# Will this change to a Trainium2 kernel pass its check?

The kernel runs 3 model parts in a row (nomic, lumina, bloom560) on the 8 cores of one Trainium2 chip. It is written with Tile and Bass and kept as a source tree under src/, which a build step joins into one file. The check builds it, runs it in the instruction-level simulator with the race detector on, and compares the outputs with a reference. The source before the change passes.

## The change

~~~diff
--- a/src/common/attn.py
+++ b/src/common/attn.py
@@ -10,17 +10,18 @@
         self.bank, self.free = k.bank, k.free
         self.s_turn = self.t_turn = 0
         self.maxed, self.exped, self.pt_free, self.negm_free = {}, {}, {}, {}
+        self.scores = {i: self.score_steps(i) for i in range(len(items))}
     def score_steps(self, i):
         h, t0, t1 = self.items[i]
         pe, dve = self.l.pe, self.l.dve
         nk = self.kt * 128
         part, negm = self.b["part"][i % 2], self.b["negm"][i % 2]
         chunks = [(c, min(512, nk - c)) for c in range(0, nk, 512)]
-        for t in range(t0, t1):
-            for j, (c, w) in enumerate(chunks):
+        for j, (c, w) in enumerate(chunks):
+            for t in range(t0, t1):
                 bank = self.s_turn % 3
                 self.s_turn += 1
-                pe.wait(self.free[bank])
+                pe.wait(self.free[bank], *(ticket for tile in (t, *range(c // 128, (c + w) // 128)) for ticket in self.k.t["heads"][tile]))
                 done = pe.tick(self.nc.tensor.matmul(self.bank(bank)[:, 0:w], self.b["qT"][:, h, t * 128 : t * 128 + 128], self.b["kT"][:, h, c : c + w], start=True, stop=True))
                 dve.wait(done)
                 self.free[bank] = dve.tick(self.nc.vector.tensor_reduce(part[:, t - t0, j : j + 1], self.bank(bank)[:, 0:w], X, MAX))
@@ -67,10 +68,13 @@
         mixed = self.free[bank] = dve.tick(self.nc.vector.tensor_tensor(self.mix(h, t0, t1), out[:, :, 0:64], recip[:, 0:n].unsqueeze(2).to_broadcast([128, n, 64]), MUL))
         yield
         self.finish(self.items[i], mixed)
+    def start(self, i, n):
+        for _ in range(n):
+            next(self.scores[i])
     def run(self, ready):
         n, pe = len(self.items), self.l.pe
         pe.wait(*ready)
-        for _ in self.score_steps(0):
+        for _ in self.scores[0]:
             warm(self.k, 5, 1)
         scores = self.begin_scores(1)
         self.max_rows(0)
@@ -93,7 +97,7 @@
         for _ in self.value_steps(n - 1):
             pass
     def begin_scores(self, i):
-        scores = self.score_steps(i) if i < len(self.items) else iter(())
+        scores = self.scores.get(i, iter(()))
         for _ in range(3):
             next(scores, None)
         return scores
--- a/src/lumina/attend.py
+++ b/src/lumina/attend.py
@@ -1,9 +1,9 @@
 from src.common.attn import Attention
 from src.lumina.config import ITEMS, KT
-def run(k):
+def attention(k):
     first, last = k.at("l_mixA"), k.at("l_mixB")
     mix = lambda h, t0, t1: first[:, t0:t1, 64 * h : 64 * h + 64] if h < 2 else last[:, t0:t1, :]
     before = [i for i in ITEMS if i[0] < 2][-1]
-    finish = lambda item, mixed: k.section.finish(k.pool, [first], mixed) if item == before else None
-    Attention(k, "l", ITEMS, KT, mix, finish).run([*k.t["heads"], k.t["zeroed"]])
+    finish = lambda item, mixed: k.section.finish(k.dve, [first], mixed) if item == before else None
+    return Attention(k, "l", ITEMS, KT, mix, finish)
 
--- a/src/lumina/qkv.py
+++ b/src/lumina/qkv.py
@@ -35,14 +35,18 @@
         [done, scale, k.t.get(f"l_rot_free{i}"), pool.now], nc.gpsimd.tensor_tensor, rot[:], a[:], rs[:].unsqueeze(2).to_broadcast([128, 6, 64]), MUL)
 def transpose_heads(k, t):
     i = t % 2
-    k.t[f"l_rot_free{i}"], k.t["heads"] = heads.transpose(k, k.at(f"l_rot{i}"), True, t, 4 + i, k.t[f"l_rot{t}"])
-def run(k, arrived):
+    k.t[f"l_rot_free{i}"], k.t["heads"][t] = heads.transpose(k, k.at(f"l_rot{i}"), True, t, 4 + i, k.t[f"l_rot{t}"])
+def run(k, arrived, attention):
+    k.t["heads"] = {}
     k.pe.wait(k.t["l_w"], k.t["l_bias"], k.t["l_ones"])
     for t in range(KT + 2):
         if t < KT:
             project_tile(k, t)
             if t == 0:
                 arrived()
+        if t == KT + 1:
+            attention.start(0, 2)
+            attention.start(1, 1)
         if t > 1:
             transpose_heads(k, t - 2)
         if t < KT:
--- a/src/nomic/attend.py
+++ b/src/nomic/attend.py
@@ -1,10 +1,10 @@
 from src.common.attn import Attention
 from src.common.names import BF
 from src.nomic.config import HEADS, ITEMS, KT
-def run(k):
+def attention(k):
     mix = lambda h, t0, t1: k.at("n_mix")[:, t0:t1, 64 * h : 64 * h + 64]
     finish = lambda item, mixed: pack(k, range(*item[1:]), mixed) if item[0] == HEADS - 1 else None
-    Attention(k, "n", ITEMS, KT, mix, finish).run([*k.t["heads"], k.t["ones"], k.t["zeroed"]])
+    return Attention(k, "n", ITEMS, KT, mix, finish)
 def pack(k, tiles, ready):
     nc, pe, dve = k.nc, k.pe, k.dve
     send = k.at("n_send")[:].rearrange("p s (u j) -> p u s j", u=2)
--- a/src/nomic/qkv.py
+++ b/src/nomic/qkv.py
@@ -45,8 +45,7 @@
     k.t[f"n_rot{t}"] = k.t[f"n_raw_free{i}"] = done
 def transpose_heads(k, t):
     i = t % 2
-    k.t[f"n_rot_free{i}"], done = heads.transpose(k, k.at(f"n_rot{i}"), t < QT, t, 6 + i, k.t[f"n_rot{t}"])
-    k.t["heads"] = done
+    k.t[f"n_rot_free{i}"], k.t["heads"][t] = heads.transpose(k, k.at(f"n_rot{i}"), t < QT, t, 6 + i, k.t[f"n_rot{t}"])
 def transpose_own(k):
     nc, pe, act = k.nc, k.pe, k.act
     own, ownT = k.at("n_own"), k.at("n_ownT")
@@ -59,6 +58,7 @@
         k.free[b] = act.do([pe.tick(inst)], nc.scalar.copy, ownT[:, :, i * 80 : i * 80 + 80], ps)
 def run(k, first, last):
     nc, dve, turned = k.nc, k.dve, 0
+    k.t["heads"] = {}
     for t in range(KT + 1):
         while turned < min(t + 1 + AHEAD[min(t, len(AHEAD) - 1)], KT):
             transpose_x(k, turned)
--- a/src/schedule.py
+++ b/src/schedule.py
@@ -28,8 +28,9 @@
         k.stream.feed()
         l_inputs.load(k)
         warm(k, 7, 10)
-        qkv.run(k, lambda: mod.silu(k, 6), lambda: consts.table(k, 4))
-        attend.run(k)
+        attention = attend.attention(k)
+        qkv.run(k, lambda: mod.silu(k, 6), lambda: (consts.table(k, 4), attention.start(0, 2)))
+        attention.run([k.t["ones"], k.t["zeroed"]])
     ex.send("n_mix", k.at("n_send")[:])
     with section(k, "modulation"):
         mod.product(k, 5)
@@ -49,15 +50,16 @@
         cache.keys(k, 0)
     store_own_y0(k)
 def lumina(k, ex):
-    with section(k, "lumina_qkv"):
-        l_qkv.run(k, lambda: k.stream.go("b_qk", k.pe.now))
-    ex.send_to_first("y0", k.at("n_y0")[:].rearrange("p h c -> p (h c)"), lambda: store_y0(k, ex))
-    ex.next_group()
     with section(k, "lumina_attention", k.dve):
+        attention = l_attend.attention(k)
+        l_qkv.run(k, lambda: k.stream.go("b_qk", k.pe.now), attention)
+        k.section.finish(k.pool, [k.at("l_zs"), k.at("l_w")], k.pe.now)
         setup.load(k)
         setup.constants(k)
         cache.load_values(k)
-        l_attend.run(k)
+        attention.run([k.t["zeroed"]])
+    ex.send_to_first("y0", k.at("n_y0")[:].rearrange("p h c -> p (h c)"), lambda: store_y0(k, ex))
+    ex.next_group()
     ex.send("mixA", k.at("l_mixA")[:])
     ex.send("mixB", k.at("l_mixB")[:])
     with section(k, "lumina_oproj"):
~~~

## Review

The diff makes Attention build its score generators early and replaces one wait on the heads tickets by waits per tile. This look reads src/common/attn.py, named in the first hunk, to see which banks, tickets and engines score_steps and run use. Which PSUM banks and which free dictionary do the score matmuls take?

~~~text
$ cat -n src/common/attn.py | sed -n '1,80p'
1	from src.common.names import EXP, MAX, MUL, X
2	from src.common.warm import warm
3	class Attention:
4	    def __init__(self, k, prefix, items, kt, mix, finish):
5	        self.items, self.mix, self.finish = items, mix, finish
6	        self.nc, self.k, self.l, self.kt = k.nc, k, k, kt
7	        self.b = {n: k.at(n) for n in ("qT", "kT", "v")}
8	        for n in ("part", "negm", "recip", f"{prefix}_pT"):
9	            self.b[n[-2:] if n[-2:] == "pT" else n] = [k.at(f"{n}{i}") for i in range(2)]
10	        self.bank, self.free = k.bank, k.free
11	        self.s_turn = self.t_turn = 0
12	        self.maxed, self.exped, self.pt_free, self.negm_free = {}, {}, {}, {}
13	    def score_steps(self, i):
14	        h, t0, t1 = self.items[i]
15	        pe, dve = self.l.pe, self.l.dve
16	        nk = self.kt * 128
17	        part, negm = self.b["part"][i % 2], self.b["negm"][i % 2]
18	        chunks = [(c, min(512, nk - c)) for c in range(0, nk, 512)]
19	        for t in range(t0, t1):
20	            for j, (c, w) in enumerate(chunks):
21	                bank = self.s_turn % 3
22	                self.s_turn += 1
23	                pe.wait(self.free[bank])
24	                done = pe.tick(self.nc.tensor.matmul(self.bank(bank)[:, 0:w], self.b["qT"][:, h, t * 128 : t * 128 + 128], self.b["kT"][:, h, c : c + w], start=True, stop=True))
25	                dve.wait(done)
26	                self.free[bank] = dve.tick(self.nc.vector.tensor_reduce(part[:, t - t0, j : j + 1], self.bank(bank)[:, 0:w], X, MAX))
27	                yield
28	        dve.wait(dve.now, self.negm_free.get(i % 2))
29	        self.maxed[i] = dve.tick(self.nc.vector.tensor_reduce(negm[:, 0 : t1 - t0], part[:, 0 : t1 - t0, 0 : len(chunks)], X, MAX, negate=True))
30	    def max_rows(self, i):
31	        h, t0, t1 = self.items[i]
32	        pe, act = self.l.pe, self.l.act
33	        bank = 3 + self.t_turn % 3
34	        self.t_turn += 1
35	        pe.wait(self.free[bank], self.maxed[i])
36	        for t in range(t0, t1):
37	            done = pe.tick(self.nc.tensor.matmul(self.bank(bank)[64:65, (t - t0) * 128 : (t - t0) * 128 + 128], self.b["negm"][i % 2][:, t - t0 : t - t0 + 1], self.k.ident, start=True, stop=True))
38	        self.negm_free[i % 2] = done
39	        act.wait(done)
40	        self.free[bank] = self.rows = act.tick(self.nc.scalar.copy(self.b["qT"][64:65, h, t0 * 128 : t1 * 128], self.bank(bank)[64:65, 0 : (t1 - t0) * 128]))
41	    def exp_step(self, i, b):
42	        h, t0, t1 = self.items[i]
43	        pe, act = self.l.pe, self.l.act
44	        w = (t1 - t0) * 128
45	        bank = 3 + self.t_turn % 3
46	        self.t_turn += 1
47	        pe.wait(self.free[bank])
48	        done = pe.tick(self.nc.tensor.matmul(self.bank(bank)[:, 0:w], self.b["kT"][:, h, b * 128 : b * 128 + 128], self.b["qT"][:, h, t0 * 128 : t1 * 128], start=True, stop=True))
49	        act.wait(done, self.pt_free.get(i % 2) if b == 0 else None)
50	        self.exped[i] = self.free[bank] = act.tick(self.nc.scalar.activation(self.b["pT"][i % 2][:, b, 0:w], self.bank(bank)[:, 0:w], EXP, scale=0.125))
51	    def value_steps(self, i):
52	        h, t0, t1 = self.items[i]
53	        pe, dve, n = self.l.pe, self.l.dve, t1 - t0
54	        bank = 6 + i % 2
55	        out = self.bank(bank)[:, 0 : n * 65].rearrange("p (t e) -> p t e", t=n)
56	        pe.wait(self.free[bank], self.exped[i])
57	        for t in range(n):
58	            for b in range(self.kt):
59	                inst = self.nc.tensor.matmul(out[:, t, :], self.b["pT"][i % 2][:, b, t * 128 : t * 128 + 128], self.b["v"][:, b, h, :], start=b == 0, stop=b == self.kt - 1)
60	            if t == n - 1:
61	                self.pt_free[i % 2] = done = pe.tick(inst)
62	            yield
63	        recip = self.b["recip"][i % 2]
64	        dve.wait(done)
65	        got = dve.tick(self.nc.vector.reciprocal(recip[:, 0:n], out[:, :, 64]))
66	        dve.wait(got)
67	        mixed = self.free[bank] = dve.tick(self.nc.vector.tensor_tensor(self.mix(h, t0, t1), out[:, :, 0:64], recip[:, 0:n].unsqueeze(2).to_broadcast([128, n, 64]), MUL))
68	        yield
69	        self.finish(self.items[i], mixed)
70	    def run(self, ready):
71	        n, pe = len(self.items), self.l.pe
72	        pe.wait(*ready)
73	        for _ in self.score_steps(0):
74	            warm(self.k, 5, 1)
75	        scores = self.begin_scores(1)
76	        self.max_rows(0)
77	        for i in range(n):
78	            values = self.value_steps(i - 1) if i else iter(())
79	            pe.wait(self.rows)
80	            for b in range(self.kt):
~~~

Scores go to banks 0 to 2, guarded by self.free, read every row of qT and kT, and the reductions write part. In the diff, the waits on zeroed and ones stay in run, after start has issued matmuls. This look follows those tickets and heads, with the names qT, kT, v, part, negm, recip and mix, over src. Who sets zeroed, ones and heads, and on which engine?

~~~text
$ grep -rnE '"zeroed"|"ones"|"heads"|"l_ones"|"n_ones"|"(qT|kT|v)"|"(part|negm|recip)|_mix[AB]?"' src
src/bloom/plan.py:14:        ("b_pT", (128, 4, 32), BF), ("b_half", (128, 16), F32), ("b_mix", (128, 16), BF), ("b_x1", f, F32), ("b_xb", f, BF),
src/bloom/attend.py:79:        k.free[1] = dve.do([moved], nc.vector.tensor_tensor, k.at("b_mix")[rows, :], o[rows, :, 2 * h + h], half[rows, :], ADD)
src/schedule.py:33:    ex.send("n_mix", k.at("n_send")[:])
src/schedule.py:61:    ex.send("mixA", k.at("l_mixA")[:])
src/schedule.py:62:    ex.send("mixB", k.at("l_mixB")[:])
src/schedule.py:103:    ffn_part(k, 2, bloom, after(6, l_ffn.rows(k, 1)), behind=lambda: k.stream.open(BEHIND_H2, k.pe.now), drain=bloom, sent="b_mix")
src/schedule.py:104:    ex.send("b_mix", k.at("b_mix")[:])
src/common/core.py:24:        return self.at("ones")[:]
src/common/attn.py:7:        self.b = {n: k.at(n) for n in ("qT", "kT", "v")}
src/common/attn.py:8:        for n in ("part", "negm", "recip", f"{prefix}_pT"):
src/common/attn.py:17:        part, negm = self.b["part"][i % 2], self.b["negm"][i % 2]
src/common/attn.py:24:                done = pe.tick(self.nc.tensor.matmul(self.bank(bank)[:, 0:w], self.b["qT"][:, h, t * 128 : t * 128 + 128], self.b["kT"][:, h, c : c + w], start=True, stop=True))
src/common/attn.py:37:            done = pe.tick(self.nc.tensor.matmul(self.bank(bank)[64:65, (t - t0) * 128 : (t - t0) * 128 + 128], self.b["negm"][i % 2][:, t - t0 : t - t0 + 1], self.k.ident, start=True, stop=True))
src/common/attn.py:40:        self.free[bank] = self.rows = act.tick(self.nc.scalar.copy(self.b["qT"][64:65, h, t0 * 128 : t1 * 128], self.bank(bank)[64:65, 0 : (t1 - t0) * 128]))
src/common/attn.py:48:        done = pe.tick(self.nc.tensor.matmul(self.bank(bank)[:, 0:w], self.b["kT"][:, h, b * 128 : b * 128 + 128], self.b["qT"][:, h, t0 * 128 : t1 * 128], start=True, stop=True))
src/common/attn.py:59:                inst = self.nc.tensor.matmul(out[:, t, :], self.b["pT"][i % 2][:, b, t * 128 : t * 128 + 128], self.b["v"][:, b, h, :], start=b == 0, stop=b == self.kt - 1)
src/common/attn.py:63:        recip = self.b["recip"][i % 2]
src/common/consts.py:17:    pool.tick(nc.gpsimd.memset(k.at("ones")[:], 1.0))
src/common/plan.py:10:    const = pack(0, ("ident", (128, 128), BF), ("ones", (128, 128), BF), ("rows", (128, 128), BF), ("table", (128, 128), F32), ("eps", (128, 3), F32))
src/common/plan.py:17:        end(folded), *((n, (128, 8, 128), BF) for n in ("b_x16s", "b_px", "b_parts")), ("b_every", (128, 8, 16), BF), ("l_mixA", (128, 8, 128), BF), ("l_mixB", (128, 8, 64), BF),
src/common/plan.py:21:        max(end(recv1), end(recv2)), ("qT", (128, 3, 1024), BF), ("kT", (128, 3, 1280), BF), ("v", (128, 10, 3, 65), BF),
src/common/plan.py:22:        *((f"{n}{i}", s, t) for i in range(2) for n, s, t in (("part", (128, 4, 3), F32), ("negm", (128, 4), BF), ("recip", (128, 4), F32))),
src/common/plan.py:28:    second = lumina.work(heads["qT"].at, end(heads))
src/common/plan.py:41:    rows = {f"l_rows{q}": Buffer({**over, **recv2}[n].at, [PARTS[q][1], 1536], BF) for q, n in ((1, "l_mixA"), (4, "l_rows0"))}
src/common/exchange.py:10:    {"mod": ("l_mod", GATHER), "n_mix": ("n_recv", SCATTER), "z": ("l_zs", GATHER), "y0": ("y0_rows", FIRST)},
src/common/exchange.py:13:    {"b_mix": ("b_every", GATHER), "b_parts": ("b_parts", GATHER), **{f"sum{q}": (f"l_sum{q}", SCATTER) for q in range(2, 5)},
src/common/heads.py:3:    dve.do([], nc.vector.memset, k.at("qT")[64:128, :, :], 0.0)
src/common/heads.py:4:    zeroed = dve.do([], nc.vector.memset, k.at("kT")[64:128, :, :], 0.0)
src/common/heads.py:5:    pool.do([zeroed, pool.now], nc.gpsimd.memset, k.at("kT")[64:65, :, :], 1.0)
src/common/heads.py:6:    k.t["ones"] = pool.do([pool.now], nc.gpsimd.memset, k.at("v")[:, :, :, 64:65], 1.0)
src/common/heads.py:7:    k.t["zeroed"] = zeroed
src/common/heads.py:9:    k.t["zeroed"] = k.pool.do([k.pe.now, k.pool.now], k.nc.gpsimd.memset, k.at("qT")[64:65, :, :], 0.0)
src/common/heads.py:17:        copies = ((k.at("kT")[0:64, :, cols], ps[0:64]), (k.at("qT")[0:64, :, cols], ps[64:128]))
src/common/heads.py:21:        copies = ((k.at("kT")[0:64, 0::2, cols], ps[0:64, 0:2]), (k.at("kT")[0:64, 1, cols], ps[64:128, 0]))
src/nomic/plan.py:11:    attn = pack(end(keep), ("n_mix", (128, QT, 192), BF), ("n_send", (96, 8, OWN), BF), ("n_pT0", (128, KT, 384), BF), ("n_pT1", (128, KT, 384), BF))
src/nomic/attend.py:5:    mix = lambda h, t0, t1: k.at("n_mix")[:, t0:t1, 64 * h : 64 * h + 64]
src/nomic/attend.py:7:    Attention(k, "n", ITEMS, KT, mix, finish).run([*k.t["heads"], k.t["ones"], k.t["zeroed"]])
src/nomic/attend.py:17:            inst = nc.tensor.transpose(ps[:, u, :], k.at("n_mix")[:, t, u * 96 : u * 96 + 96], k.ident)
src/nomic/qkv.py:36:    v = act.tick(nc.scalar.copy(k.at("v")[:, t, :, 0:64], both[:, 192:384].rearrange("p (h e) -> p h e", h=HEADS)))
src/nomic/qkv.py:49:    k.t["heads"] = done
(50 lines in all)
~~~

Scores go to banks 0 to 2 behind self.free, and start would issue them inside qkv.run. This look reads the nomic qkv loop. At which tile t does the callback last run against transpose_heads, and which banks does the loop use?

~~~text
$ cat -n src/nomic/qkv.py | sed -n '1,80p'
1	from src.common import heads
2	from src.common.names import BF, MUL
3	from src.common.rotary import rotate
4	from src.nomic.config import HEADS, KB, KT, QT
5	AHEAD = (1, 1, 2, 2, 3)
6	def transpose_x(k, t):
7	    nc, pe = k.nc, k.pe
8	    x, xT = k.at("n_x0" if t < 5 else "n_x1"), k.at("n_xT")
9	    b = 4 + t % 2
10	    ps = k.bank(b, BF)[:, 0 : KB * 128].rearrange("p (b c) -> p b c", b=KB)
11	    pe.wait(k.t["n_x"][t], k.free[b])
12	    for i in range(KB):
13	        inst = nc.tensor.transpose(ps[:, i, :], x[:, t % 5, i::KB], k.ident)
14	    done = pe.tick(inst)
15	    lane, copy = (k.act, nc.scalar.copy) if t % 3 == 2 else (k.dve, nc.vector.tensor_copy)
16	    lane.wait(done)
17	    k.free[b] = k.t[f"n_xT{t}"] = lane.tick(copy(xT[:, :, t * 128 : t * 128 + 128], ps))
18	def project_tile(k, t):
19	    nc, pe, act = k.nc, k.pe, k.act
20	    b0, w = 2 * (t % 2), k.at("n_w")
21	    both = k.bank(b0, n=2)
22	    pe.wait(k.t[f"n_xT{t}"], k.free[b0], k.free[b0 + 1])
23	    for i in range(KB):
24	        lhsT = k.at("n_xT")[:, i, t * 128 : t * 128 + 128]
25	        inst = nc.tensor.matmul(both[:, 0:384], lhsT, w[:, 0:2, i, :], start=i == 0, stop=i == KB - 1)
26	        if t < QT:
27	            inst = nc.tensor.matmul(both[:, 512:704], lhsT, w[:, 2, i, :], start=i == 0, stop=i == KB - 1)
28	    done = pe.tick(inst)
29	    raw, i = k.at(f"n_raw{t % 2}"), t % 2
30	    act.wait(done, k.t.get(f"n_raw_free{i}"))
31	    if t < QT:
32	        src = both.rearrange("p (n c) -> p n c", n=2)[:, :, 0:192].rearrange("p n (h e) -> p n h e", e=64)
33	        k.t[f"n_raw{t}"] = act.tick(nc.scalar.copy(raw[:].rearrange("p (h n) e -> p n h e", n=2), src))
34	    else:
35	        k.t[f"n_raw{t}"] = act.tick(nc.scalar.copy(raw[:, 0:3, :], both[:, 0:192].rearrange("p (h e) -> p h e", e=64)))
36	    v = act.tick(nc.scalar.copy(k.at("v")[:, t, :, 0:64], both[:, 192:384].rearrange("p (h e) -> p h e", h=HEADS)))
37	    k.free[b0] = k.free[b0 + 1] = v
38	def rotate_tile(k, t):
39	    i, n = t % 2, 2 if t < QT else 1
40	    raw, b, rot = (k.at(f"n_{name}{i}")[:, 0 : 3 * n, :].rearrange("p (h n) e -> p h n e", n=n) for name in ("raw", "rb", "rot"))
41	    cos = k.at("n_cos")[:, t, :].unsqueeze(1).unsqueeze(1).to_broadcast([128, 3 * n, 2, 32])
42	    sin = k.at("n_sin")[:, t, :, :].rearrange("p two i -> p (two i)").unsqueeze(1).unsqueeze(1).to_broadcast([128, 3, n, 64])
43	    k.dve.wait(k.t.get(f"n_rot_free{i}"))
44	    done = rotate(k, raw, rot, b, rot, cos, sin, k.t[f"n_raw{t}"], None)
45	    k.t[f"n_rot{t}"] = k.t[f"n_raw_free{i}"] = done
46	def transpose_heads(k, t):
47	    i = t % 2
48	    k.t[f"n_rot_free{i}"], done = heads.transpose(k, k.at(f"n_rot{i}"), t < QT, t, 6 + i, k.t[f"n_rot{t}"])
49	    k.t["heads"] = done
50	def transpose_own(k):
51	    nc, pe, act = k.nc, k.pe, k.act
52	    own, ownT = k.at("n_own"), k.at("n_ownT")
53	    for i in range(2):
54	        b = 4 + i
55	        ps = k.bank(b, BF)[:, 0 : KB * 80].rearrange("p (b c) -> p b c", b=KB)
56	        pe.wait(k.t["n_own"], k.free[b])
57	        for j in range(KB):
58	            inst = nc.tensor.transpose(ps[:, j, :], own[:, i, j * 128 : j * 128 + 128], k.ident[0:80, 0:80])
59	        k.free[b] = act.do([pe.tick(inst)], nc.scalar.copy, ownT[:, :, i * 80 : i * 80 + 80], ps)
60	def run(k, first, last):
61	    nc, dve, turned = k.nc, k.dve, 0
62	    for t in range(KT + 1):
63	        while turned < min(t + 1 + AHEAD[min(t, len(AHEAD) - 1)], KT):
64	            transpose_x(k, turned)
65	            turned += 1
66	        if t == 0:
67	            first()
68	            k.pe.wait(k.t["n_w"])
69	        if t < KT:
70	            project_tile(k, t)
71	        else:
72	            transpose_own(k)
73	            last()
74	        if t:
75	            transpose_heads(k, t - 1)
76	        if t in (0, 5):
77	            signed, raw = k.at("n_sin")[:, t : t + 5], k.at("n_sinr")[:, t : t + 5, :]
78	            dve.do([k.t["n_tab"][t // 5]], nc.vector.tensor_scalar, signed[:, :, 0, :], raw, -1.0, None, MUL)
79	            dve.wait(dve.do([], nc.vector.tensor_copy, signed[:, :, 1, :], raw))
80	        if t < KT:
~~~

At t equal to KT the callback last runs before transpose_heads(k, KT - 1); projection uses banks 0 to 3, transposes 4 to 7. The zero and one fills of qT, kT and v are in src/common/heads.py lines 3 to 9. Which tickets does heads.transpose return, and on which engines are the fills and the copies?

~~~text
$ cat -n src/common/heads.py | sed -n '1,40p'
1	def fill(k):
2	    nc, dve, pool = k.nc, k.dve, k.pool
3	    dve.do([], nc.vector.memset, k.at("qT")[64:128, :, :], 0.0)
4	    zeroed = dve.do([], nc.vector.memset, k.at("kT")[64:128, :, :], 0.0)
5	    pool.do([zeroed, pool.now], nc.gpsimd.memset, k.at("kT")[64:65, :, :], 1.0)
6	    k.t["ones"] = pool.do([pool.now], nc.gpsimd.memset, k.at("v")[:, :, :, 64:65], 1.0)
7	    k.t["zeroed"] = zeroed
8	def clear_max(k):
9	    k.t["zeroed"] = k.pool.do([k.pe.now, k.pool.now], k.nc.gpsimd.memset, k.at("qT")[64:65, :, :], 0.0)
10	def transpose(k, rot, both, t, bank, ready):
11	    nc, pe, cols = k.nc, k.pe, slice(t * 128, t * 128 + 128)
12	    ps = k.bank(bank, rot.dtype)[:, 0:384].rearrange("p (h c) -> p h c", h=3)
13	    pe.wait(ready, k.free[bank])
14	    if both:
15	        for h in range(3):
16	            inst = nc.tensor.transpose(ps[:, h, :], rot[:, 2 * h : 2 * h + 2, :].rearrange("p n e -> p (n e)"), k.ident)
17	        copies = ((k.at("kT")[0:64, :, cols], ps[0:64]), (k.at("qT")[0:64, :, cols], ps[64:128]))
18	    else:
19	        nc.tensor.transpose(ps[:, 0, :], rot[:, 0:2, :].rearrange("p n e -> p (n e)"), k.ident)
20	        inst = nc.tensor.transpose(ps[0:64, 1, :], rot[:, 2, :], k.ident)
21	        copies = ((k.at("kT")[0:64, 0::2, cols], ps[0:64, 0:2]), (k.at("kT")[0:64, 1, cols], ps[64:128, 0]))
22	    done = pe.tick(inst)
23	    first = k.dve.do([done], nc.vector.tensor_copy, *copies[0])
24	    k.free[bank] = last = k.act.do([done, first], nc.scalar.copy, *copies[1])
25	    return done, (first, last)
~~~

The nomic loop calls last before the final transpose_heads. The diff starts the lumina scores in src/lumina/qkv.py at t equal to KT + 1. This look reads that file. Which tiles have been transposed there, and which banks and engines does the loop use?

~~~text
$ cat -n src/lumina/qkv.py | sed -n '1,60p'
1	from src.common import heads
2	from src.common.names import ADD, EXP, LN, MUL, SQUARE, X
3	from src.common.rotary import rotate
4	from src.lumina.config import EPS, HEADS, KT
5	def project_tile(k, t):
6	    nc, pe, act = k.nc, k.pe, k.act
7	    b0, w = 2 * (t % 2), k.at("l_w")
8	    both = k.bank(b0, n=2)
9	    pe.wait(k.free[b0], k.free[b0 + 1])
10	    for n in range(2):
11	        cols, out = slice(288 * n, 288 * n + 288), both[:, 224 + 288 * n : 512 + 288 * n]
12	        nc.tensor.matmul(out, k.at("l_ones")[:], k.at("l_bias")[:, cols], start=True, stop=False)
13	        for i in range(6):
14	            inst = nc.tensor.matmul(out, k.at("l_zs")[:, t, i * 128 : i * 128 + 128], w[:, i, cols], start=False, stop=i == 5)
15	    done = pe.tick(inst)
16	    i = t % 2
17	    kq = both[:, 224:608].rearrange("p (n h e) -> p n h e", n=2, e=64)
18	    mixed = lambda ap: ap.rearrange("p (h n) e -> p n h e", n=2)
19	    act.wait(done, k.t.get(f"l_ss_free{i}"), k.t.get(f"l_raw_free{i}"))
20	    k.t[f"l_sq{t}"] = act.tick(nc.scalar.activation(mixed(k.at(f"l_sqh{i}")[:]), kq, SQUARE))
21	    k.t[f"l_raw{t}"] = act.tick(nc.scalar.copy(mixed(k.at(f"l_raw{i}")[:]), kq))
22	    k.free[b0] = k.free[b0 + 1] = act.tick(nc.scalar.copy(k.at("v")[:, t, :, 0:64], both[:, 608:800].rearrange("p (h e) -> p h e", h=HEADS)))
23	def rotate_tile(k, t):
24	    nc, act, dve, pool, i = k.nc, k.act, k.dve, k.pool, t % 2
25	    ss, ln, rs = k.at(f"l_ss{i}"), k.at(f"l_lnh{i}"), k.at(f"l_rs{i}")
26	    k.t[f"l_ss_free{i}"] = summed = dve.do([k.t[f"l_sq{t}"]], nc.vector.tensor_reduce, ss[:], k.at(f"l_sqh{i}")[:], X, ADD)
27	    done = act.do([summed], nc.scalar.activation, ln[:], ss[:], LN, scale=1.0 / 64, bias=k.eps[EPS])
28	    scale = act.do([done, k.t.get(f"l_rs_free{i}")], nc.scalar.activation, rs[:], ln[:], EXP, scale=-0.5)
29	    raw, a, b = (k.at(f"l_{name}{i}")[:].rearrange("p (h n) e -> p h n e", n=2) for name in ("raw", "ra", "rb"))
30	    cos, sin = (k.at("l_tabs")[:, n, :, t, :].unsqueeze(1).to_broadcast([128, 3, 2, 64]) for n in range(2))
31	    done = rotate(k, raw, a, b, a, cos, sin, k.t[f"l_raw{t}"], k.t.get(f"l_rs_free{i}"))
32	    k.t[f"l_raw_free{i}"] = done
33	    a, rot = k.at(f"l_ra{i}"), k.at(f"l_rot{i}")
34	    k.t[f"l_rot{t}"] = k.t[f"l_rs_free{i}"] = pool.do(
35	        [done, scale, k.t.get(f"l_rot_free{i}"), pool.now], nc.gpsimd.tensor_tensor, rot[:], a[:], rs[:].unsqueeze(2).to_broadcast([128, 6, 64]), MUL)
36	def transpose_heads(k, t):
37	    i = t % 2
38	    k.t[f"l_rot_free{i}"], k.t["heads"] = heads.transpose(k, k.at(f"l_rot{i}"), True, t, 4 + i, k.t[f"l_rot{t}"])
39	def run(k, arrived):
40	    k.pe.wait(k.t["l_w"], k.t["l_bias"], k.t["l_ones"])
41	    for t in range(KT + 2):
42	        if t < KT:
43	            project_tile(k, t)
44	            if t == 0:
45	                arrived()
46	        if t > 1:
47	            transpose_heads(k, t - 2)
48	        if t < KT:
49	            rotate_tile(k, t)
~~~

Zeroed tickets come from src/common/heads.py lines 3 to 9. The diff puts the lumina qkv work into the attention section and moves the send of y0 and next_group behind it in src/schedule.py. This look reads that file. Where are the fills called, and what stood between the qkv and attention sections?

~~~text
$ cat -n src/schedule.py | sed -n '1,78p'
1	from src.bloom import attend as b_attend
2	from src.bloom import cache, final, setup
3	from src.bloom import ffn as b_ffn
4	from src.common import consts, heads
5	from src.common.arena import SLAB
6	from src.common.core import Core
7	from src.common.exchange import Exchange
8	from src.common.names import BF
9	from src.common.plan import BEHIND_H2, BEHIND_OPROJ, BEHIND_SCORES, loads, whole
10	from src.common.section import section
11	from src.common.warm import warm
12	from src.lumina import attend as l_attend
13	from src.lumina import ffn as l_ffn
14	from src.lumina import fold, mod, z
15	from src.lumina import inputs as l_inputs
16	from src.lumina import oproj as l_oproj
17	from src.lumina import qkv as l_qkv
18	from src.lumina.config import PARTS
19	from src.nomic import attend, ffn, inputs, oproj, output, qkv
20	def nomic(k, ex):
21	    with section(k, "nomic_attention"):
22	        inputs.load_weights(k)
23	        inputs.load(k)
24	        consts.fill(k)
25	        consts.load(k)
26	        heads.fill(k)
27	        fold.fill(k)
28	        k.stream.feed()
29	        l_inputs.load(k)
30	        warm(k, 7, 10)
31	        qkv.run(k, lambda: mod.silu(k, 6), lambda: consts.table(k, 4))
32	        attend.run(k)
33	    ex.send("n_mix", k.at("n_send")[:])
34	    with section(k, "modulation"):
35	        mod.product(k, 5)
36	    ex.send("mod", k.at("l_own")[:])
37	    with section(k, "nomic_tail"):
38	        k.nc.scalar.preload_act_table_set(k.EXP_LN)
39	        heads.clear_max(k)
40	        l_inputs.tables(k)
41	        warm(k, 7, 2)
42	        oproj.run(k)
43	        ffn.run(k)
44	        z.run(k)
45	    ex.send("z", k.at("l_z")[:].rearrange("p b c -> p (b c)"))
46	    with section(k, "nomic_rows"):
47	        fold.split_bias(k)
48	        output.run(k)
49	        cache.keys(k, 0)
50	    store_own_y0(k)
51	def lumina(k, ex):
52	    with section(k, "lumina_qkv"):
53	        l_qkv.run(k, lambda: k.stream.go("b_qk", k.pe.now))
54	    ex.send_to_first("y0", k.at("n_y0")[:].rearrange("p h c -> p (h c)"), lambda: store_y0(k, ex))
55	    ex.next_group()
56	    with section(k, "lumina_attention", k.dve):
57	        setup.load(k)
58	        setup.constants(k)
59	        cache.load_values(k)
60	        l_attend.run(k)
61	    ex.send("mixA", k.at("l_mixA")[:])
62	    ex.send("mixB", k.at("l_mixB")[:])
63	    with section(k, "lumina_oproj"):
64	        l_oproj.run(k)
65	    for q in range(len(PARTS)):
66	        with section(k, f"lumina_h{q}"):
67	            l_oproj.part(k, q)
68	        if q < 2:
69	            send_h(k, ex, q)
70	    ex.send("x16", k.at("b_x16")[:].rearrange("p b t -> p (b t)"))
71	    with section(k, "lumina_wait"):
72	        k.nc.scalar.preload_act_table_set(k.EXP_TANH)
73	        k.stream.open(BEHIND_OPROJ, k.pe.now)
74	        warm(k, 4, 16)
75	def send_h(k, ex, q):
76	    ex.send(f"h2_{q}", k.at(f"l_h{q}")[:].rearrange("p b j -> p (b j)"))
77	def after(n, side):
78	    for _ in range(n):
~~~

The grep pointed to src/common/plan.py lines 10 to 41 for qT, kT, v, part and l_mixA. The diff moves section boundaries, so placement counts. This look reads the plan. Which tiles share bytes with part, negm, recip, qT and the mix tiles, and until when?

~~~text
$ cat -n src/common/plan.py | sed -n '1,70p'
1	from src.bloom import plan as bloom
2	from src.common.arena import SLAB, Buffer, end, pack
3	from src.common.names import BF, F32
4	from src.lumina import plan as lumina
5	from src.lumina.config import KB, PARTS
6	from src.nomic import plan as nomic
7	SLOTS, KEPT, ONCE, TURNED = 28, range(10, 21), range(4), range(4, 8)
8	BEHIND_OPROJ, BEHIND_SCORES, BEHIND_H2 = range(28, 29), range(29, 33), range(33, 34)
9	def whole():
10	    const = pack(0, ("ident", (128, 128), BF), ("ones", (128, 128), BF), ("rows", (128, 128), BF), ("table", (128, 128), F32), ("eps", (128, 3), F32))
11	    kept = lumina.persist(end(const))
12	    folded = lumina.folded(end(kept))
13	    received = {q: (128, 8, KB * n) for q, (_, n) in enumerate(PARTS)}
14	    over = pack(end(kept), ("l_sum0", received[0], BF), ("l_sum4", received[4], BF), ("l_rows0", (PARTS[0][1], 1536), BF))
15	    recv1 = pack(end(folded), ("l_zs", (128, 8, 768), BF), ("n_recv", (96, 8, 160), BF))
16	    recv2 = pack(
17	        end(folded), *((n, (128, 8, 128), BF) for n in ("b_x16s", "b_px", "b_parts")), ("b_every", (128, 8, 16), BF), ("l_mixA", (128, 8, 128), BF), ("l_mixB", (128, 8, 64), BF),
18	        *((f"l_rows{q}", (PARTS[q][1], 1536), BF) for q in (2, 3)),
19	    )
20	    heads = pack(
21	        max(end(recv1), end(recv2)), ("qT", (128, 3, 1024), BF), ("kT", (128, 3, 1280), BF), ("v", (128, 10, 3, 65), BF),
22	        *((f"{n}{i}", s, t) for i in range(2) for n, s, t in (("part", (128, 4, 3), F32), ("negm", (128, 4), BF), ("recip", (128, 4), F32))),
23	    )
24	    ring = pack(SLAB - SLOTS * 4096, *((f"ring{i}", (128, 2048), BF) for i in range(SLOTS)))
25	    down = lumina.sums(ring["ring0"].at)
26	    first = nomic.work(end(heads))
27	    tabs = lumina.tables(end(first))
28	    second = lumina.work(heads["qT"].at, end(heads))
29	    low = bloom.persist(second["l_pT1"].end, ring[f"ring{TURNED.start}"].at)
30	    third = bloom.work(low["b_vv"].end)
31	    sum1 = pack(end(low), ("l_sum1", received[1], BF))
32	    h = pack(ring[f"ring{KEPT.stop}"].at, ("l_recvA", (128, 8, 128), BF), ("l_recvB", (128, 8, 64), BF), *((f"l_h2_{q}", shape, BF) for q, shape in received.items()))
33	    late_slots = {
34	        f"ring{i}": Buffer(at + 4096 * j, [128, 2048], BF)
35	        for at, slots in ((down["l_part1"].end, BEHIND_OPROJ), (low["b_kT"].at, BEHIND_SCORES), (h["l_h2_2"].at, BEHIND_H2))
36	        for j, i in enumerate(slots)
37	    }
38	    assert late_slots["ring28"].end == ring[f"ring{ONCE.stop - 1}"].end and end(second) <= low["b_vv"].end and end(third) <= ring["ring0"].at
39	    assert low["b_kT"].end == ring[f"ring{TURNED.stop - 1}"].end == late_slots["ring32"].end
40	    n_w = {"n_w": Buffer(folded["l_w"].at, [128, 3, 6, 192], BF)}
41	    rows = {f"l_rows{q}": Buffer({**over, **recv2}[n].at, [PARTS[q][1], 1536], BF) for q, n in ((1, "l_mixA"), (4, "l_rows0"))}
42	    late = {f"l_sum{q}": Buffer(h[n].at, list(received[q]), BF) for q, n in ((2, "l_h2_1"), (3, "l_recvA"))}
43	    assert late["l_sum3"].end <= h["l_h2_1"].at and late["l_sum2"].end <= h["l_h2_2"].at
44	    assert end(over) <= end(folded) and end(tabs) <= ring["ring0"].at and end(h) <= SLAB
45	    assert end(sum1) <= ring[f"ring{KEPT.start}"].at, f"{end(sum1)} past slot {KEPT.start} at {ring[f'ring{KEPT.start}'].at}"
46	    parts = [const, kept, folded, over, recv1, recv2, heads, first, tabs, second, down, low, third, sum1, ring, h, late, late_slots, n_w, rows]
47	    out = {name: b for part in parts for name, b in part.items()}
48	    assert sum(map(len, parts)) == len(out), "two buffers of one name"
49	    return out
50	def loads(ins):
51	    n_o, n_ffn = nomic.loads(ins)
52	    l_qkv, l_o, l_ffn = lumina.loads(ins)
53	    return lumina.loads_mod(ins) + n_o + n_ffn[:18] + l_qkv + n_ffn[18:] + bloom.loads_keys(ins), l_o + l_ffn + bloom.loads(ins), "b_k"
~~~

The plan shows recv1 and recv2 both at end(folded), so l_mixA and l_mixB lie over l_zs, first is laid out from end(heads), second from qT's offset and end(heads), and low from the end of l_pT1 and a ring slot. Hazards: l_mixA over l_zs, pT over qkv scratch, n_y0 overwritten before its later send, qT and kT fills unwaited, section release order. How do section and finish hold and release these tiles?

~~~text
$ cat -n src/common/section.py | sed -n '1,80p'
1	from contextlib import contextmanager
2	class Section:
3	    def __init__(self, k):
4	        self.k, self.done, self.listed, self.counts = k, {}, set(), {}
5	    def mark(self, lane, tensors):
6	        if lane.name not in self.k.marks:
7	            self.k.marks[lane.name] = self.k.tc.alloc_semaphore(f"mark_{lane.name}")
8	        sem = self.k.marks[lane.name]
9	        self.counts[sem] = self.counts.get(sem, 0) + 1
10	        lane.engine.nop().then_inc(sem, 1)
11	        self.done[sem, self.counts[sem]] = [t[:] for t in tensors]
12	        self.listed |= {t.name for t in tensors}
13	    def finish(self, lane, tensors, *tickets):
14	        lane.wait(*tickets)
15	        self.mark(lane, tensors)
16	@contextmanager
17	def section(k, name, by=None):
18	    k.section, lane = s, by = Section(k), by or k.pool
19	    with k.tc.tile_critical(name=name, done=s.done):
20	        yield
21	        lane.wait(k.pe.now, k.act.now, k.dve.now, k.pool.now)
22	        aps = (getattr(x, "bass_ap", None) for inst in k.nc.cur_bb.bb.instructions for x in (*inst.ins, *inst.outs))
23	        used = {ap.tensor.name for ap in aps if ap is not None} - s.listed
24	        s.mark(lane, [t for t in (*k.arena.tensors.values(), *k.arena.psum) if t.name in used])
~~~

Section.finish puts a mark on one lane and lists tensors as done at that count; the closing mark takes the other arena and PSUM tensors that instructions of the current block name. In the changed order l_attend.attention calls k.at on l_mixA and l_pT before qkv calls k.at on l_zs, whose bytes l_mixA covers. What does the arena do when a name over live bytes is asked for?

~~~text
$ cat -n src/common/arena.py | sed -n '1,80p'
1	from src.common.names import BF, F32
2	SLAB = 212_736
3	BYTES = {BF: 2, F32: 4}
4	class Buffer:
5	    def __init__(self, at, shape, dtype):
6	        self.at, self.shape, self.dtype = at, shape, dtype
7	        n = BYTES[dtype]
8	        for s in shape[1:]:
9	            n *= s
10	        self.end = at + (n + 31) // 32 * 32
11	def pack(at, *rows):
12	    out = {}
13	    for name, shape, dtype in rows:
14	        out[name] = Buffer(at, list(shape), dtype)
15	        at = out[name].end
16	    assert at <= SLAB, f"{name} ends at {at}"
17	    return out
18	def end(plan):
19	    return max(b.end for b in plan.values())
20	class Arena:
21	    def __init__(self, nc, base, plan):
22	        self.nc, self.base, self.plan = nc, base, plan
23	        self.tensors = {}
24	        self.psum = [nc.alloc_psum_tensor(f"banks{i}", [128, 1024], F32) for i in range(0, 8, 2)]
25	        self.bank_free = [None] * 8
26	    def at(self, name):
27	        if name not in self.tensors:
28	            b = self.plan[name]
29	            self.tensors[name] = self.nc.alloc_sbuf_tensor_at(name, b.shape, b.dtype, offset=self.base + b.at)
30	        return self.tensors[name]
31	    def bank(self, i, dtype=F32, n=1):
32	        ap = self.psum[i // 2][:, i % 2 * 512 : (i % 2 + n) * 512]
33	        return ap if dtype == F32 else ap.bitcast(dtype)
~~~

The arena places each name at a fixed offset and evicts nothing, so early k.at calls do not move tiles, and overlap within one section is left to the engine waits. The plan calls lumina.work(heads["qT"].at, end(heads)). Do l_pT0, l_pT1 share bytes with l_raw, l_ra, l_rb or l_rot, and what do tables and folded hold?

~~~text
$ cat -n src/lumina/plan.py | sed -n '1,70p'
1	from src.common.arena import pack
2	from src.common.names import BF, F32
3	from src.common.stream import matrix
4	from src.lumina.config import D, KB, KT, MOST, OWN, PARTS
5	def persist(at):
6	    return pack(
7	        at, ("l_cond", (128, 2, 12), F32), ("l_c12", (128, 12), BF), ("l_own", (128, 9), F32), ("l_mod", (128, 8, 9), F32), ("l_scale", (128, 2, 12), F32),
8	        ("l_shift", (128, 12), BF), ("l_xT", (128, 6, OWN), BF), ("l_ln", (128, OWN), F32), ("l_r", (128, OWN), F32),
9	    )
10	def folded(at):
11	    return pack(at, ("l_w", (128, 6, 576), BF), ("l_wt", (128, 576), F32), ("l_bias", (128, 576), BF), ("l_ones", (128, 128), BF))
12	def tables(at):
13	    return pack(at, ("l_cos", (128, KT, 32), BF), ("l_sin", (128, KT, 32), BF), ("l_gain", (128, 2, 64), BF), ("l_tabs", (128, 2, 2, KT, 64), BF))
14	def work(heads, at):
15	    front = pack(
16	        at, ("l_c6", (128, 6, OWN), F32), ("l_sq6", (128, 6, OWN), BF), ("l_z", (128, 6, OWN), BF),
17	        *((f"l_{n}{i}", s, t) for i in range(2) for n, s, t in (
18	            ("raw", (128, 6, 64), BF), ("ra", (128, 6, 64), BF), ("rb", (128, 6, 64), BF), ("rot", (128, 6, 64), BF),
19	            ("sqh", (128, 6, 64), BF), ("ss", (128, 6), F32), ("lnh", (128, 6), F32), ("rs", (128, 6), F32))),
20	    )
21	    attn = pack(at, ("l_pT0", (128, KT, 512), BF), ("l_pT1", (128, KT, 512), BF))
22	    tail = pack(
23	        heads, ("l_res", (128, KB, OWN), F32), *((f"l_h{q}", (128, KB, n), BF) for q, (_, n) in enumerate(PARTS)), ("l_c", (128, KB, OWN), F32),
24	        *((f"l_{n}{i}", (128, 256), F32) for i in range(2) for n in ("tanh", "silu")), *((f"l_hid{i}", (128, 4, 256), BF) for i in range(2)),
25	    )
26	    over = {**pack(tail["l_tanh0"].at, ("l_mT", (128, KB, OWN), BF), ("l_sq", (128, KB, OWN), BF)), **pack(tail["l_h0"].at, ("l_xb", (128, KB, OWN), BF))}
27	    assert tail["l_hid1"].end <= attn["l_pT1"].end and tail["l_res"].end <= at
28	    last = pack(tail["l_c"].at, *((f"l_{n}{i}", (128, KB, MOST), t) for n, t in (("y", F32), ("yT", BF)) for i in range(2)))
29	    sums = pack(tail["l_hid1"].end, ("l_s", (128, 4, KB * MOST), F32))
30	    return {**front, **attn, **tail, **over, **last, **sums}
31	def sums(at):
32	    return pack(at, *((f"l_part{i}", (128, 8 * KB * MOST), BF) for i in range(2)))
33	def loads_mod(ins):
34	    w = ins["lumina_w_mod"]
35	    return [("l_wmod", (128, 4, 384), [(0, w[u * 512 : u * 512 + 512, c * 384 : c * 384 + 384])]) for c in range(3) for u in range(3)]
36	def loads(ins):
37	    qkv = []
38	    for u in range(4):
39	        rows = slice(u * 384, u * 384 + 384)
40	        qkv.append(("l_qkv", (128, 3, 576), [(192 * i, ins[f"lumina_w_{n}"][rows, :]) for i, n in enumerate("kqv")]))
41	    ffn = [unit for n in ("gate", "up", "down") for unit in matrix(f"l_{n}", ins[f"lumina_w_{n}"], 4, 512)]
42	    return qkv, loads_o(ins["lumina_w_o"]), ffn
43	def loads_o(w):
44	    out = []
45	    for c in range(0, D, 512):
46	        for u in range(2):
47	            out.append(("l_o", (128, 4, 512), [((0, 0), w[768 * u : 768 * u + 768, c : c + 512].rearrange("(k q) c -> q k c", q=192)[0:128])]))
48	        pairs = w[:, c : c + 512].rearrange("(m two q) c -> two q m c", two=2, q=192)
49	        out.append(("l_o", (128, 4, 512), [((64 * two, 0), pairs[two, 128:192]) for two in range(2)]))
50	    return out
~~~

l_pT0 starts at end(heads), the base that the plan also gives nomic.work, and l_pT0 and l_pT1 cover the l_raw to l_rot scratch. The changed order sends n_y0, named in src/schedule.py line 54, after the attention that writes pT. At which offset does n_y0 lie, and under how many bytes of l_pT?

~~~text
$ cat -n src/nomic/plan.py | sed -n '1,50p'
1	from src.common.arena import end, pack
2	from src.common.names import BF, F32
3	from src.common.stream import matrix
4	from src.nomic.config import FB, KB, KT, OWN, QT
5	def work(at):
6	    keep = pack(at, ("n_own", (80, 2, 768), BF), ("n_ownT", (128, KB, OWN), BF))
7	    front = pack(
8	        end(keep), ("n_cos", (128, KT, 32), BF), ("n_sin", (128, KT, 2, 32), BF), ("n_sinr", (128, KT, 32), BF), *((f"n_{n}{i}", (128, 6, 64), BF) for i in range(2) for n in ("raw", "rb", "rot")),
9	        ("n_xT", (128, KB, KT * 128), BF), ("n_x0", (128, 5, 768), BF), ("n_x1", (128, 5, 768), BF),
10	    )
11	    attn = pack(end(keep), ("n_mix", (128, QT, 192), BF), ("n_send", (96, 8, OWN), BF), ("n_pT0", (128, KT, 384), BF), ("n_pT1", (128, KT, 384), BF))
12	    tail = pack(
13	        attn["n_pT0"].at, ("n_res", (128, KB, OWN), F32), ("n_ln", (128, OWN), F32), ("n_r", (128, OWN), F32), ("n_y0T", (128, KB, OWN), BF),
14	        ("n_c", (128, KB, OWN), F32), ("n_sq", (128, KB, OWN), BF), ("n_xb", (128, KB, OWN), BF),
15	        ("n_hid", (128, FB, OWN), BF), *((f"n_{n}{i}", (128, 3, OWN), F32) for i in range(2) for n in ("tanh", "silu")),
16	        ("n_y0", (80, 2, 768), BF),
17	    )
18	    return {**keep, **front, **attn, **tail}
19	def loads(ins):
20	    ffn = []
21	    for c in range(3):
22	        for n in ("gate", "up"):
23	            ffn += matrix(f"n_{n}", ins[f"nomic_w_{n}"][:, c * 1024 : c * 1024 + 1024], 2, 1024)
24	    return matrix("n_o", ins["nomic_w_o"], 8, 256, 96), ffn + matrix("n_down", ins["nomic_w_down"], 8, 256)
~~~

n_y0 is the final buffer of the nomic tail pack and starts behind n_silu1, so it lies past l_pT1, but bloom.persist begins at the end of l_pT1. Two questions stay for the diff's reordered setup.load, cache.load_values and start: which b_ tiles those loads write and from which queue, and whether rotate in src/common/rotary.py uses Pool before the transposes?

~~~text
$ grep -rnE '"b_[A-Za-z0-9]+", (\(|f,)|def (persist|load_values|load|constants|rotate)\b|dma_start|\bsin\b|b_vv|gpsimd.tensor_tensor' src
src/bloom/setup.py:4:def load(k):
src/bloom/setup.py:6:    sem.tick(k.nc.sync.dma_start(k.at("b_slope")[:], k.ins["bloom560_slope"][:].unsqueeze(1)))
src/bloom/setup.py:7:    k.t["b_small"] = sem.tick(k.nc.sync.dma_start(k.at("b_bv")[:], k.ins["bloom560_b_v"][:].unsqueeze(0)))
src/bloom/setup.py:8:def constants(k):
src/bloom/plan.py:5:def persist(values, keys):
src/bloom/plan.py:6:    return {**pack(values, ("b_vv", (128, 16, 2, 4, 64), BF)), **pack(keys, ("b_kT", (128, 16, 4, 128), BF))}
src/bloom/plan.py:10:        at, ("b_bias", (32, 512), F32), ("b_qbd", (128, 512), BF), ("b_sel", (2, 32), BF), ("b_slope", (2, 1), BF), ("b_neg", (32, 1), F32), ("b_bv", (1, 128), BF),
src/bloom/plan.py:11:        ("b_part0", f, BF), ("b_x16", f, BF), ("b_x", f, BF), ("b_c", f, F32), ("b_sq", f, BF), ("b_ln", (128, 16), F32), ("b_r", (128, 16), F32), ("b_t", f, F32),
src/bloom/plan.py:12:        ("b_hT", f, BF), ("b_hT2", (128, KB, 16, 2), BF), ("b_kn", (128, 16), BF), ("b_vn", (32, 128), BF), ("b_sc", (32, 513), F32),
src/bloom/plan.py:13:        ("b_pn", (32, 513), BF), ("b_negm", (32, 1), F32), ("b_sum", (32, 1), F32), ("b_rec", (32, 1), F32), ("b_last", (32, 1), F32), ("b_diag", (32, 32), BF),
src/bloom/plan.py:14:        ("b_pT", (128, 4, 32), BF), ("b_half", (128, 16), F32), ("b_mix", (128, 16), BF), ("b_x1", f, F32), ("b_xb", f, BF),
src/bloom/plan.py:15:        ("b_pre", (128, 4, 16), F32), ("b_cube", (128, 4, 16), F32), ("b_tanh", (128, 4, 16), F32), ("b_hid", (128, 4, 16), BF), ("b_part", (128, 128), BF),
src/bloom/plan.py:16:        ("b_total", f, F32), ("b_yT", f, BF), ("b_y2", (16, 1024), BF),
src/bloom/plan.py:20:    return [("b_k", (128, 8, 256), [((0, 0), keys[b : b + 4].rearrange("b h (p j) e -> p (b h) (j e)", j=4))]) for b in range(0, 16, 4)]
src/bloom/plan.py:23:    qk = ("b_qk", (128, 8, 256), [(0, i("w_q")), (128, i("w_k"))])
src/bloom/plan.py:24:    return [qk, ("b_v", (128, 8, 128), [(0, i("w_v"))])] + matrix("b_o", i("w_o"), 8, 256) + matrix("b_up", i("w_up"), 8, 256) + matrix("b_down", i("w_down"), 4, 512)
src/bloom/cache.py:2:def load_values(k):
src/bloom/cache.py:3:    sem, src, dst = Load(k.tc, "b_vv"), k.ins["bloom560_v_past"], k.at("b_vv")
src/bloom/cache.py:6:        k.t["b_vv"] = sem.tick(k.nc.sync.dma_start(to, ap))
src/bloom/attend.py:66:    pe.wait(turned, k.t["b_vv"])
src/bloom/attend.py:70:                values = k.at("b_vv")[:, b, h, j : j + 2, :].rearrange("p j e -> p (j e)")
src/schedule.py:124:    k.nc.scalar.dma_start(k.outs[2][:, :], k.at("b_y2")[:])
src/schedule.py:147:        k.nc.scalar.dma_start(place(h, j, rows)[0], mine[rows, :])
src/schedule.py:148:    ex.send_to_first(f"y1_{q}", mine[:], lambda: [k.nc.sync.dma_start(place(h, j, rows)[1:], others[:, rows, :]) for h, j, rows in pieces(q)])
src/schedule.py:152:        k.nc.scalar.dma_start(out[256 + 512 * h : 320 + 512 * h, :], y0[0:64, h, :])
src/schedule.py:153:        k.nc.scalar.dma_start(out[128 * h : 128 * h + 16, :], y0[64:80, h, :])
src/schedule.py:157:        k.nc.sync.dma_start(out[320 + 512 * h : 768 + 512 * h, :].rearrange("(r j) c -> r j c", r=7), rows[1:, 0:64, h, :])
src/schedule.py:158:        k.nc.sync.dma_start(out[128 * h + 16 : 128 * h + 128, :].rearrange("(r j) c -> r j c", r=7), rows[1:, 64:80, h, :])
src/common/norm.py:48:        return k.pool.do([moved, k.pool.now], k.nc.gpsimd.tensor_tensor, self.r, self.ln, k.at("eps")[:, 2:3].to_broadcast([128, self.width]), POW)
src/common/stream.py:64:                self.ready[i] = self.sems[self.slot[i]].tick(lane.engine.dma_start(view[p0 : p0 + p, :, col : col + c], src))
src/common/consts.py:22:def load(k):
src/common/consts.py:28:        k.t["cond" if lane is cond else "rows"] = lane.tick(k.nc.gpsimd.dma_start(k.at("rows")[first : first + n, :], src.rearrange("(n p) -> n p", p=128)))
src/common/plan.py:17:        end(folded), *((n, (128, 8, 128), BF) for n in ("b_x16s", "b_px", "b_parts")), ("b_every", (128, 8, 16), BF), ("l_mixA", (128, 8, 128), BF), ("l_mixB", (128, 8, 64), BF),
src/common/plan.py:30:    third = bloom.work(low["b_vv"].end)
src/common/plan.py:38:    assert late_slots["ring28"].end == ring[f"ring{ONCE.stop - 1}"].end and end(second) <= low["b_vv"].end and end(third) <= ring["ring0"].at
src/common/rotary.py:2:def rotate(k, x, a, b, out, cos, sin, ready, free):
src/common/rotary.py:11:    for to, other, s in zip(halves(b), reversed(halves(x)), halves(sin)):
src/nomic/inputs.py:7:            ticket = sem.tick(engine.dma_start(dst[:, t0:t1, :], rows[:, t0:t1, :]))
src/nomic/inputs.py:9:            ticket = sem.tick(engine.dma_start(dst[:, 4, :], src[bass.ds(h * 128, 128), :]))
src/nomic/inputs.py:14:        k.t["n_w"] = sem.tick(k.nc.scalar.dma_start(k.at("n_w")[:, i], k.ins[f"nomic_w_{name}"].rearrange("(p b) c -> p b c", b=6)))
(57 lines in all)
~~~

The grep put b_slope, b_bv and b_vv on sync DMAs, with b_vv starting at l_pT1's end, and showed no line of src/common/rotary.py naming gpsimd.tensor_tensor; the body of rotate, setup.constants and the exchange stay unread. The open question that weighs most is the kT row 64 memset on Pool, src/common/heads.py:5, against the early nomic scores. Does the race detector find that pair unordered?

## Verdict

1. The change issues two nomic score steps from last(), and three lumina steps before the final transpose_heads; waits on heads become waits per tile.
2. Before, Attention.run made PE wait for heads, ones and zeroed ahead of the first nomic score. Now ones and zeroed are awaited in the nomic run, after start.
3. Nomic scores read all 128 rows of kT and qT (attn.py:24). heads.py:3-4 zero rows 64-127 on DVE; heads tickets from heads.py:23 come later on DVE and cover that. heads.py:5 then writes kT row 64 on Pool. The tickets at heads.py:23-25 are PE, DVE and Act, and no printed rotary.py line shows a Pool step, so nothing read orders that memset before the early matmul. This weighs most.
4. Lumina: PE waits on l_rot from Pool (qkv.py:34, heads.py:13), later on Pool than clear_max, so that path is covered.
5. Banks 0 to 2 are guarded by k.free, attn.py:23; tiles 0 to 3 of nomic and 0 to 6 of lumina are already transposed.
6. l_mixA over l_zs, and l_pT over the qkv scratch: the writers wait for PE work that follows projections and transposes, attn.py:49 and 64.
7. The arena is static (arena.py:26-30), so early k.at calls evict nothing. n_y0 lies past l_pT1; its overlap with what setup.constants writes, next_group, and the body of rotate were not read and stay open, likely harmless except rotate.

Forecast: data race.

## The check

~~~text
tile_stack_nomic_lumina_bloom560.py: 45 modules, 1772 lines
E   concourse.bass_interp.WorkerRaceCondition: Worker process crashed during simulation: 1 (exit code 1), 2 (exit code 1), 3 (exit code 1), 4 (exit code 1), 5 (exit code 1), 6 (exit code 1), 7 (exit code 1), 8 (exit code 1)
E   Worker 1 raised bass_rust.RaceCondition: Single-core race (core 0)
E   READ(timed_kernel/kT_165) without proper synchronization with prior op WRITE(timed_kernel/kT_165) which is Pool instruction #27, but this READ is only synchronized with Pool instructions through #11.
E   Prior Instruction I-169 :  PL Memset wait:S[pool]>=6 out=[dt.bfloat16@timed_kernel/kT_165_set+245760:[[3840, 1], [1, 3840]]] mode=Const constant=16256  update:S[pool]++1 layer=timed_kernel
E   Current Instruction I-682 :  PE Matmult out=[dt.float32@banks0_set:[[1024, 128], [1, 512]]] in=[dt.bfloat16@timed_kernel/kT_165_set:[[3840, 128], [1, 512]], dt.bfloat16@timed_kernel/qT_163_set:[[3072, 128], [1, 128]]] start_tensor_calc=True stop_tensor_calc=True tile_size=(128, 128) tile_position=(0, 0)  update:S[pe]++1 layer=timed_kernel
E   Prior WRITE AP: PhysicalAccessPattern(ap=[[3840, 1], [1, 3840]], offset=245760, dtype=dt.bfloat16, dynamic_ap_info=None, memref='timed_kernel/kT_165', memsetref='timed_kernel/kT_165_set', shape_register=None, bass_ap=None)
E   Current READ AP: PhysicalAccessPattern(ap=[[3840, 128], [1, 512]], offset=0, dtype=dt.bfloat16, dynamic_ap_info=None, memref='timed_kernel/kT_165', memsetref='timed_kernel/kT_165_set', shape_register=None, bass_ap=None)
E   Shadow view of prior WRITE:179
E   Shadow view of current READ:392
E   Prior Instruction Traceback:
E     File "test_sim_stack_nomic_lumina_bloom560.py", line 1161, in test_tile_stack_nomic_lumina_bloom560
E       _rtest()
E     File "test_sim_stack_nomic_lumina_bloom560.py", line 867, in test_tile_stack_nomic_lumina_bloom560
E       _ret = tile_stack_nomic_lumina_bloom560_kernel(tc, ins, outs)
E     File "src/main.py:8, in tile_stack_nomic_lumina_bloom560_kernel
E       schedule__run(tc, ins, outs)
E     File "src/schedule.py:171, in schedule__run
E       schedule__nomic(k, ex)
E     File "src/schedule.py:26, in schedule__nomic
E       common_heads__fill(k)
E     File "src/common/heads.py:5, in common_heads__fill
E       pool.do([zeroed, pool.now], nc.gpsimd.memset, k.at("kT")[64:65, :, :], 1.0)
E     File "src/common/lanes.py:17, in do
E       return self.tick(call(*args, **kw))
E   Current Instruction Traceback:
E     File "test_sim_stack_nomic_lumina_bloom560.py", line 1161, in test_tile_stack_nomic_lumina_bloom560
E       _rtest()
E     File "test_sim_stack_nomic_lumina_bloom560.py", line 867, in test_tile_stack_nomic_lumina_bloom560
E       _ret = tile_stack_nomic_lumina_bloom560_kernel(tc, ins, outs)
E     File "src/main.py:8, in tile_stack_nomic_lumina_bloom560_kernel
E       schedule__run(tc, ins, outs)
E     File "src/schedule.py:171, in schedule__run
E       schedule__nomic(k, ex)
E     File "src/schedule.py:32, in schedule__nomic
E       nomic_qkv__run(k, lambda: lumina_mod__silu(k, 6), lambda: (common_consts__table(k, 4), attention.start(0, 2)))
E     File "src/nomic/qkv.py:73, in nomic_qkv__run
E       last()
E     File "src/schedule.py:32, in <lambda>
E       nomic_qkv__run(k, lambda: lumina_mod__silu(k, 6), lambda: (common_consts__table(k, 4), attention.start(0, 2)))
E     File "src/common/attn.py:73, in start
...
E     File "src/common/attn.py:25, in score_steps
E       done = pe.tick(self.nc.tensor.matmul(self.bank(bank)[:, 0:w], self.b["qT"][:, h, t * 128 : t * 128 + 128], self.b["kT"][:, h, c : c + w], start=True, stop=True))
E   caused by RuntimeError: in instruction I-682: OpDebugInfo(OpDebugInfoData { op_name: None, tensorizer_id: None, filename: Some("tile_stack_nomic_lumina_bloom560.py"), lineno: Some(900), bass_funcname: Some("common_attn__Attention.score_steps"), kernel_name: Some("test_tile_stack_nomic_lumina_bloom560:timed_kernel"), 
E   (The other workers' errors are in this exception's `raised`, and on stderr.)
1 failed
~~~

## Finding the cause

The detector answered: the early Matmult reads kT while the memset of src/common/heads.py:5, Pool instruction 27, is unsynchronized; PE is ordered with Pool only through 11. The traceback names src/common/lanes.py:17. How does a lane attach a wait, and does a ticket on ones also cover the earlier Pool memset of kT?

~~~text
$ cat -n src/common/lanes.py | sed -n '1,50p'
1	class Lane:
2	    def __init__(self, tc, engine, name):
3	        self.engine, self.name = engine, name
4	        self.sem, self.count, self.seen = tc.alloc_semaphore(name), 0, {}
5	    def tick(self, inst):
6	        inst.then_inc(self.sem, 1)
7	        self.count += 1
8	        return self, self.count
9	    def wait(self, *tickets):
10	        for ticket in tickets:
11	            source, count = ticket or (self, 0)
12	            if self.seen.get(source.name, 0) < count:
13	                self.engine.wait_ge(source.sem, count)
14	                self.seen[source.name] = count
15	    def do(self, tickets, call, *args, **kw):
16	        self.wait(*tickets)
17	        return self.tick(call(*args, **kw))
18	    @property
19	    def now(self):
20	        return self, self.count
21	class Load:
22	    def __init__(self, tc, name):
23	        self.sem, self.name, self.count = tc.alloc_semaphore(name), name, 0
24	    def tick(self, inst):
25	        inst.then_inc(self.sem, 16)
26	        self.count += 16
27	        return self, self.count
~~~

A wait is an engine wait_ge on one counter per lane, so a PE wait on the ones ticket, counted after the kT memset on the same Pool counter, covers both. A question stayed open from the diff: the later y0 send and next_group. What do send_to_first and next_group in src/common/exchange.py, named by the earlier grep, wait for or release?

~~~text
$ cat -n src/common/exchange.py | sed -n '1,75p'
1	from contextlib import ExitStack
2	from concourse.libnrt import PhysicalAddress, get_dma_mask_from_physical, logical_to_physical_core_id
3	from concourse.mybir import EngineType
4	CORES = 8
5	ARMS = 256
6	ALL = [list(range(CORES))]
7	GATHER, SCATTER = ("R p c -> S p R c", "repeat"), ("R p s f -> s p R f", "rearrange")
8	FIRST = ("to core 0", None)
9	GROUPS = (
10	    {"mod": ("l_mod", GATHER), "n_mix": ("n_recv", SCATTER), "z": ("l_zs", GATHER), "y0": ("y0_rows", FIRST)},
11	    {"mixA": ("l_recvA", SCATTER), "mixB": ("l_recvB", SCATTER), "x16": ("b_x16s", GATHER), **{f"h2_{q}": (f"l_h2_{q}", GATHER) for q in range(5)},
12	     "b_part0": ("b_px", GATHER), **{f"sum{q}": (f"l_sum{q}", SCATTER) for q in range(2)}},
13	    {"b_mix": ("b_every", GATHER), "b_parts": ("b_parts", GATHER), **{f"sum{q}": (f"l_sum{q}", SCATTER) for q in range(2, 5)},
14	     **{f"y1_{q}": (f"y1_rows{q}", FIRST) for q in range(5)}},
15	)
16	class Exchange:
17	    def __init__(self, k, dram):
18	        self.k, self.dram, self.stack, self.group = k, dram, ExitStack(), -1
19	    def next_group(self):
20	        self.stack.close()
21	        self.group += 1
22	        self.transfers = GROUPS[self.group]
23	        self.outs = {name: self.dram[buf][:, :] if buf in self.dram else self.k.at(buf)[:] for name, (buf, _) in self.transfers.items()}
24	        self.cc = self.stack.enter_context(self.k.tc.collective(replica_groups=ALL, shared_outs=list(self.outs.values()), sems=len(self.outs)))
25	    def send(self, name, src):
26	        pattern, form = self.transfers[name][1]
27	        out, sem = self._out_and_sem(name)
28	        inc = self.cc.remote_dma_broadcast_einops(out, src, remote_sem=sem, **{form: pattern})
29	        self.cc.wait_inc(sem, inc, acquire=[out])
30	    def send_to_first(self, name, src, store=None):
31	        (out, sem), n = self._out_and_sem(name), src.shape[0]
32	        for arm in self.k.tc.SwitchCoreId([EngineType.Pool, EngineType.SP], n=ARMS):
33	            rank = arm.logical % CORES
34	            if rank == 0:
35	                self.cc.wait_inc(sem, sum(_mask(arm, r).bit_count() for r in range(1, CORES)), acquire=[out])
36	                if store:
37	                    store()
38	            else:
39	                to = _address(arm, 0)
40	                self.cc.remote_dma(out[n * rank : n * rank + n, :], src, remote_sem=sem, pid=to.pnc, routing_id=to.rid, dma_engine_mask=_mask(arm, rank))
41	    def _out_and_sem(self, name):
42	        return self.outs[name], self.cc.sems[list(self.transfers).index(name)]
43	    def close(self):
44	        self.stack.close()
45	def _physical(arm, rank):
46	    return logical_to_physical_core_id(arm.logical - arm.logical % CORES + rank, int(arm) // 128)
47	def _address(arm, rank):
48	    return PhysicalAddress.from_phys(_physical(arm, rank))
49	def _mask(arm, rank):
50	    return get_dma_mask_from_physical(_physical(arm, rank), _physical(arm, 0))
~~~

The look showed that next_group closes the collective with l_zs among its shared outputs and that the y0 send switches Pool and SP by core; no explicit engine wait on the attention stands in those lines, so that order stays likely fine but unproven. Does a PE wait on ones and zeroed ahead of the early nomic scores remove the reported race?

The message names kT: the read is the score Matmult I-682 of src/common/attn.py:25, the write the Pool memset of row 64 at src/common/heads.py:5, Pool instruction 27, while PE is ordered with Pool only through 11. The diff line in src/schedule.py:32 calls attention.start(0, 2) from last(), inside qkv.run at src/nomic/qkv.py:73. The wait on ones and zeroed is reached later, in attention.run. The wait in score_steps now names self.free[bank] and the heads tickets; those heads tickets come from DVE and Act copies at src/common/heads.py:23-24 into rows 0 to 63. The ones ticket is a later count on the same Pool counter than the kT memset, so a PE wait on it before start orders both.

~~~diff
--- a/src/schedule.py
+++ b/src/schedule.py
@@ -29,7 +29,7 @@
         l_inputs.load(k)
         warm(k, 7, 10)
         attention = attend.attention(k)
-        qkv.run(k, lambda: mod.silu(k, 6), lambda: (consts.table(k, 4), attention.start(0, 2)))
+        qkv.run(k, lambda: mod.silu(k, 6), lambda: (consts.table(k, 4), k.pe.wait(k.t["ones"], k.t["zeroed"]), attention.start(0, 2)))
         attention.run([k.t["ones"], k.t["zeroed"]])
     ex.send("n_mix", k.at("n_send")[:])
     with section(k, "modulation"):
~~~

The kT race goes, because PE waits for the ones ticket, counted after the memset on the Pool counter. The lumina start is likely ordered by the l_rot tickets from Pool. The check likely passes; the remaining doubt is l_mixA over l_zs while the first collective is still open.

~~~text
tile_stack_nomic_lumina_bloom560.py: 45 modules, 1772 lines
Relative error of output 0 in the simulator: 3.199e-03
Relative error of output 1 in the simulator: 3.838e-03
Relative error of output 2 in the simulator: 6.006e-03
1 passed
~~~

## Why

In the changed src/schedule.py, last() calls attention.start(0, 2), so two nomic score matmuls are issued before Attention.run makes PE wait for ones and zeroed. They read all 128 rows of kT, while the heads tickets of src/common/heads.py stand for copies into rows 0 to 63. Row 64 is written by the Pool memset at heads.py:5. The first run raised RaceCondition on that pair: the memset is Pool instruction 27, and PE was synchronized with Pool only through 11. With a PE wait on ones and zeroed before start, the check passed; the runs do not separate the two tickets, but ones is the one counted on Pool after the memset.

In these runs, nomic scores raced on kT when issued before PE's wait on ones and zeroed, and held when that wait preceded the first score.

Read before the verdict: src/common/attn.py:1-80, src/nomic/qkv.py:1-80, src/common/heads.py:1-40, src/lumina/qkv.py:1-60, src/schedule.py:1-78, src/common/plan.py:1-70, src/common/section.py:1-80, src/common/arena.py:1-80, src/lumina/plan.py:1-70, src/nomic/plan.py:1-50.
